# Will this change to a Trainium2 kernel pass its check?

The kernel runs 3 model parts in a row (ditl, mixerb, mamba370) on the 8 cores of one Trainium2 chip. It is written with Tile and Bass and kept as a source tree under src/, which a build step joins into one file. The check builds it, runs it in the instruction-level simulator with the race detector on, and compares the outputs with a reference. The source before the change passes.

## The change

~~~diff
--- a/src/common/mlp.py
+++ b/src/common/mlp.py
@@ -18,10 +18,10 @@
         last = max(m for m in range(len(made)) if banks[m] // 2 == pair)
         sec.free(made[last], prog.banks.pair(pair))
     return made
-def down_parts(prog, sec, w, hid, part, made, groups, whole=None, free=()):
+def down_parts(prog, sec, w, hid, part, made, groups, whole=None, free=(), hidden=None):
     nc, pe, act, dve = prog.nc, prog.pe, prog.act, prog.dve
     last = hid.shape[1] - 1
-    for m in range(last + 1):
+    for m in hidden or range(last + 1):
         pe.after(made[m] if made else None)
         for i, (bank, tiles) in enumerate(groups):
             if m == 0 and i < len(free):
@@ -31,6 +31,7 @@
                 inst = nc.tensor.matmul(out[:, k * N : (k + 1) * N], w[:, m, ft * 128 : (ft + 1) * 128], hid[:, m, :],
                                         start=m == 0 and k == 0, stop=m == last, skip_group_check=True)
             if m < last:
+                sec.hold(pe, prog.banks.pair(bank // 2))
                 continue
             ready = pe.up(inst)
             src = out[:, 0 : len(tiles) * N].rearrange("p (f r t) -> p f r t", f=len(tiles), r=8)
--- a/src/ditl/ffn.py
+++ b/src/ditl/ffn.py
@@ -1,5 +1,5 @@
 from concourse import mybir
-from src.common import tables, warm
+from src.common import tables
 from src.common.mlp import down_parts, up_gelu
 from src.common.elementwise import along
 from src.ditl.config import B_UP, FT, OWN
@@ -9,18 +9,18 @@
     sb, h2, hid = prog.sb, prog.sb("h2_all_" + half), prog.sb("hid_" + half)
     with prog.section("ffn_up_" + half) as sec:
         tables.load(prog, "gelu")
-        if half == "b":
-            warm.keep(prog, sec, DOWN[0][0], 10)
         up_gelu(prog, sec, sb("w_up"), [h2[:, :, ft, :] for ft in range(FT)], hid, sb("col_a")[:, B_UP : B_UP + 4], UP_BANKS)
         if half == "a":
             tables.load(prog, "exp")
         sec.hold(prog.act, hid, sb("col_a"))
         sec.hold(prog.pe, h2)
-def down(prog, half):
+def down(prog, half, name="", hidden=None):
     nc, sb, pool = prog.nc, prog.sb, prog.pool
     hid, x1 = sb("hid_" + half), sb("x1_" + half)
-    with prog.section("ffn_down_" + half) as sec:
-        down_parts(prog, sec, sb("w_dn"), hid, sb("part_" + half), None, DOWN)
+    with prog.section(f"ffn_down_{half}{name}") as sec:
+        down_parts(prog, sec, sb("w_dn"), hid, sb("part_" + half), None, DOWN, hidden=hidden)
+        if hidden and hidden[-1] < 3:
+            return
         m = pool.up(nc.gpsimd.tensor_tensor(x1[:], x1[:], along(sb("gated")[:, 1, :], OWN), ALU.add))
         sec.free(m, x1, sb("gated"))
 
--- a/src/ditl/proj.py
+++ b/src/ditl/proj.py
@@ -32,5 +32,5 @@
             ready = dve.up(nc.vector.tensor_tensor(x1[:, tiles, :], x1[:, tiles, :], sb("xoT")[:, tiles, own], ALU.add))
         sec.free(ready, prog.banks.pair(0))
         norm2.normalize(prog, sec, half, m, ready)
-        warm.keep(prog, sec, WARM_BANK, 4)
+        warm.keep(prog, sec, WARM_BANK, 2 if half == "b" else 4)
 
--- a/src/mixerb/block.py
+++ b/src/mixerb/block.py
@@ -1,8 +1,8 @@
 from src.mixerb import channel_mix, channel_norm, rows, token_mix
 def run(prog, block, every):
     with prog.section(f"block{block}") as sec:
-        ready, counted = rows.normalize(prog, sec, block, every)
-        mixed = token_mix.mix(prog, sec, block, every, ready, counted)
+        ready, counted, read = rows.normalize(prog, sec, block, every)
+        mixed = token_mix.mix(prog, sec, block, every, ready, counted, read)
         normed, copied = channel_norm.normalize(prog, sec, block, mixed)
         channel_mix.run(prog, sec, block, normed, copied)
 
--- a/src/mixerb/rows.py
+++ b/src/mixerb/rows.py
@@ -9,11 +9,12 @@
     nc, sb, pe, act, dve = prog.nc, prog.sb, prog.pe, prog.act, prog.dve
     st, h, xn, gain = sb("row_stats"), sb("ht"), sb("xn"), sb(f"g_t{block}")
     tables.load(prog, "gelu")
-    warm.keep(prog, sec, WARM_ROWS, 16 if block else 8)
-    counted = columns(prog, sec)
+    if block:
+        warm.keep(prog, sec, WARM_ROWS, 14)
     x = [prog.banks.b16(b)[:, 0:D] for b in ROW_BANKS]
     turned = [pe.up(turn_tile(prog, prog.banks.b16(ROW_BANKS[j]), [every], j)) for j in range(2)]
-    warm.keep(prog, sec, WARM_ROWS, 5)
+    counted = columns(prog, sec)
+    warm.keep(prog, sec, WARM_ROWS, 2)
     dve.after(counted)
     shifted = dve.up(nc.vector.scalar_tensor_tensor(st[:, SHIFT : SHIFT + 2], st[:, MEAN : MEAN + 2], -1.0, st[:, RSTD : RSTD + 2], ALU.mult, ALU.mult))
     dve.after(turned[0])
@@ -27,7 +28,7 @@
     sec.hold(pe, every, sb("ident"))
     sec.hold(act, xn, st)
     sec.hold(dve, xn, st, h, gain)
-    return ready, counted
+    return ready, counted, (m, on_act)
 def columns(prog, sec):
     nc, sb, pe, dve = prog.nc, prog.sb, prog.pe, prog.dve
     out, row = prog.banks.f32(STAT_BANK), sb("stat_all")
--- a/src/mixerb/token_mix.py
+++ b/src/mixerb/token_mix.py
@@ -1,18 +1,20 @@
 from concourse import mybir
 from src.common import tables
-from src.mixerb.config import B_T, B_TD, B_TU, HALF, W1_BANK, X1_PAIRS
+from src.mixerb.config import B_T, B_TU, HALF, W1_BANK, X1_PAIRS
 ACTF = mybir.ActivationFunctionType
-def mix(prog, sec, block, every, ready, free):
+def mix(prog, sec, block, every, ready, free, read):
     nc, sb, banks = prog.nc, prog.sb, prog.banks
     pe, act = prog.pe, prog.act
-    h, u, tu, td, line, ones, w1 = sb("ht"), sb("u"), sb(f"tu{block}"), sb(f"td{block}"), sb("rows"), sb("ones_row"), sb("w1")
-    sec.hold(pe, h, tu, td, line, ones, u, w1, every, sb("ident"))
+    h, u, tu, td, line, w1 = sb("ht"), sb("u"), sb(f"tu{block}"), sb(f"td{block}"), sb("rows"), sb("w1")
+    sec.hold(pe, h, tu, td, line, u, w1, every, sb("ident"))
     made = []
     pe.after(free)
     for m in range(3):
         for n in range(2):
             b = B_T[block] + n * HALF
             nc.tensor.matmul(banks.wide(m, HALF)[:, n, :], w1[:, block, m * 128 : (m + 1) * 128], line[0:1, b : b + HALF], start=True, stop=False)
+    pe.after(*read)
+    residual(prog, every, 0)
     for m in range(3):
         for j in range(2):
             pe.after(ready[j] if m == 0 else None)
@@ -25,23 +27,25 @@
                                                 bias=sb("col_b")[:, b : b + 1])))
     tables.load(prog, "exp")
     sec.hold(act, sb("col_b"), u)
+    pe.after(made[0])
+    residual(prog, every, 1)
     parts = [(j, n, banks.wide(X1_PAIRS[j], HALF)[:, n, :]) for j in range(2) for n in range(2)]
-    for j, n, out in parts:
-        pe.after(made[0] if j else None)
-        first = B_TD[block] + j * 128
-        nc.tensor.matmul(out, line[0:1, first : first + 128], ones[0:1, 0:HALF], start=True, stop=False)
-        for ft in range(3):
-            for q in range(4):
-                nc.tensor.matmul(out[32 * q : 32 * q + 32, ft * 128 : (ft + 1) * 128], every[:, 4 * j + q, 3 * n + ft, :], sb("ident")[:],
-                                 start=False, stop=False)
     mixed = []
     for m in range(3):
         pe.after(made[m])
         for j, n, out in parts:
-            inst = nc.tensor.matmul(out, td[:, m, j * 128 : (j + 1) * 128], u[:, m, n * HALF : (n + 1) * HALF], start=False, stop=m == 2)
+            inst = nc.tensor.matmul(out, td[:, m, j * 128 : (j + 1) * 128], u[:, m, n * HALF : (n + 1) * HALF], start=False, stop=m == 2,
+                                    skip_group_check=True)
             if m == 2 and n == 1:
                 mixed.append(pe.up(inst))
     return mixed
+def residual(prog, every, j):
+    for n in range(2):
+        out = prog.banks.wide(X1_PAIRS[j], HALF)[:, n, :]
+        for ft in range(3):
+            for q in range(4):
+                prog.nc.tensor.matmul(out[32 * q : 32 * q + 32, ft * 128 : (ft + 1) * 128], every[:, 4 * j + q, 3 * n + ft, :], prog.sb("ident")[:],
+                                      start=ft == 0, stop=False, skip_group_check=True)
 def sums_of_up(prog, block):
     nc, sb, pe, act, w1 = prog.nc, prog.sb, prog.pe, prog.act, prog.sb("w1")
     tu, out = sb(f"tu{block}"), prog.banks.f32(W1_BANK)[0:1, 0:384]
--- a/src/schedule.py
+++ b/src/schedule.py
@@ -62,12 +62,13 @@
     ffn.down(prog, "b")
     exchange.scatter("part_b", sb("part_b"))
     ffn.up(prog, "a")
+    ffn.down(prog, "a", "0", (0, 1))
     finish.finish(prog, "b")
     exchange.gather("y0_b", sb("y0_b")[:, 0:6, :])
     enter.stats(prog, 0, sb("y0_b"))
     exchange.gather_rows("stat0", sb("stat_row"))
     token_mix.sums_of_up(prog, 0)
-    ffn.down(prog, "a")
+    ffn.down(prog, "a", "1", (2, 3))
     exchange.let_pass("y0_all_b")
     exchange.gather("y0_rest", sb("y0_b")[:, 6:8, :])
     exchange.scatter("part_a", sb("part_a"))
~~~

## Review

The diff drops the line/ones bias matmul for X1 in token_mix.mix and moves the residual transposes of j = 0 ahead, with start set at ft == 0 for each quarter q. The file named in that hunk is opened first: which matmuls opened the banks before, and which banks and biases does the rest of the file name?

~~~text
$ cat -n src/mixerb/token_mix.py | sed -n '1,70p'
1	from concourse import mybir
2	from src.common import tables
3	from src.mixerb.config import B_T, B_TD, B_TU, HALF, W1_BANK, X1_PAIRS
4	ACTF = mybir.ActivationFunctionType
5	def mix(prog, sec, block, every, ready, free):
6	    nc, sb, banks = prog.nc, prog.sb, prog.banks
7	    pe, act = prog.pe, prog.act
8	    h, u, tu, td, line, ones, w1 = sb("ht"), sb("u"), sb(f"tu{block}"), sb(f"td{block}"), sb("rows"), sb("ones_row"), sb("w1")
9	    sec.hold(pe, h, tu, td, line, ones, u, w1, every, sb("ident"))
10	    made = []
11	    pe.after(free)
12	    for m in range(3):
13	        for n in range(2):
14	            b = B_T[block] + n * HALF
15	            nc.tensor.matmul(banks.wide(m, HALF)[:, n, :], w1[:, block, m * 128 : (m + 1) * 128], line[0:1, b : b + HALF], start=True, stop=False)
16	    for m in range(3):
17	        for j in range(2):
18	            pe.after(ready[j] if m == 0 else None)
19	            for n in range(2):
20	                inst = nc.tensor.matmul(banks.wide(m, HALF)[:, n, :], tu[:, j, m * 128 : (m + 1) * 128], h[:, j, n * HALF : (n + 1) * HALF],
21	                                        start=False, stop=j == 1)
22	        act.after(pe.up(inst))
23	        b = B_TU[block] + m
24	        made.append(act.up(nc.scalar.activation(u[:, m, :].rearrange("p (n f) -> p n f", n=2), banks.wide(m, HALF), ACTF.Gelu_apprx_tanh,
25	                                                bias=sb("col_b")[:, b : b + 1])))
26	    tables.load(prog, "exp")
27	    sec.hold(act, sb("col_b"), u)
28	    parts = [(j, n, banks.wide(X1_PAIRS[j], HALF)[:, n, :]) for j in range(2) for n in range(2)]
29	    for j, n, out in parts:
30	        pe.after(made[0] if j else None)
31	        first = B_TD[block] + j * 128
32	        nc.tensor.matmul(out, line[0:1, first : first + 128], ones[0:1, 0:HALF], start=True, stop=False)
33	        for ft in range(3):
34	            for q in range(4):
35	                nc.tensor.matmul(out[32 * q : 32 * q + 32, ft * 128 : (ft + 1) * 128], every[:, 4 * j + q, 3 * n + ft, :], sb("ident")[:],
36	                                 start=False, stop=False)
37	    mixed = []
38	    for m in range(3):
39	        pe.after(made[m])
40	        for j, n, out in parts:
41	            inst = nc.tensor.matmul(out, td[:, m, j * 128 : (j + 1) * 128], u[:, m, n * HALF : (n + 1) * HALF], start=False, stop=m == 2)
42	            if m == 2 and n == 1:
43	                mixed.append(pe.up(inst))
44	    return mixed
45	def sums_of_up(prog, block):
46	    nc, sb, pe, act, w1 = prog.nc, prog.sb, prog.pe, prog.act, prog.sb("w1")
47	    tu, out = sb(f"tu{block}"), prog.banks.f32(W1_BANK)[0:1, 0:384]
48	    with prog.section(f"w_tu_sums{block}") as sec:
49	        for j in range(2):
50	            inst = nc.tensor.matmul(out, sb("ones")[:, 0:1], tu[:, j, :], start=j == 0, stop=j == 1)
51	        m = pe.up(inst)
52	        sec.free(m, tu, sb("ones"))
53	        act.after(m)
54	        m = act.up(nc.scalar.copy(w1[:, block, :], out))
55	        sec.free(m, w1, prog.banks.pair(W1_BANK // 2))
~~~

Old line 32 opened each X1 bank with the B_TD bias, start=True; the file's banks are wide(m), X1_PAIRS and W1_BANK. The diff removes the bias and lets residual open the X1 pair of j = 0 before the Gelu and that of j = 1 after made[0]. Which pairs are X1_PAIRS and the neighbouring ROW, STAT, WARM and W1 banks, and who else uses them or B_TD?

~~~text
$ grep -rnE 'B_TD|X1_PAIRS|W1_BANK|WARM_ROWS|ROW_BANKS|STAT_BANK|WARM_BANK|_BANKS? =|DOWN\b|DOWN =|_PAIRS? =|ones_row' src
src/ditl/norm1.py:6:WARM_BANK = 4
src/ditl/norm1.py:36:        warm.keep(prog, sec, WARM_BANK, 3)
src/ditl/norm1.py:43:                warm.keep(prog, sec, WARM_BANK, 4)
src/ditl/proj.py:8:BANKS, WARM_BANK = (0, 1), 5
src/ditl/proj.py:35:        warm.keep(prog, sec, WARM_BANK, 4)
src/ditl/mix.py:3:O_BANKS, T_BANK = (4, 5), 6
src/ditl/mod.py:4:BANK, COND_BANK = 6, 4
src/ditl/mod.py:13:        m = pe.up(nc.tensor.matmul(col, row[:], sb("ones_row")[0:1, 0:1], start=True, stop=True))
src/ditl/mod.py:14:        sec.free(m, row, sb("ones_row"))
src/ditl/attention.py:4:S_BANKS, PT_BANKS = (0, 1, 2), (3, 7)
src/ditl/ffn.py:7:UP_BANKS, DOWN = (0, 1, 2, 3), ((4, (0, 1)), (5, (2, 3)), (6, (4, 5)), (7, (6, 7)))
src/ditl/ffn.py:13:            warm.keep(prog, sec, DOWN[0][0], 10)
src/ditl/ffn.py:23:        down_parts(prog, sec, sb("w_dn"), hid, sb("part_" + half), None, DOWN)
src/ditl/qkv.py:6:Q_BANK, K_BANK, V_BANK = 4, 7, 6
src/ditl/qkv.py:7:WARM_BANK = 5
src/ditl/qkv.py:30:        warm.keep(prog, sec, WARM_BANK, 6)
src/ditl/qkv.py:52:        nc.tensor.matmul(out, sb("ones_row")[0:1, 0:128], sb("b_v")[:], start=True, stop=False)
src/ditl/qkv.py:56:    sec.free(m, hT, sb("w_v"), sb("b_v"), sb("ones_row"), prog.banks.pair(V_BANK // 2))
src/mixerb/sums.py:5:from src.mixerb.config import B_DN, FT, OWN, SUM_BANK, WARM_BANK
src/mixerb/sums.py:16:        warm.keep(prog, sec, WARM_BANK, 14 if block == 0 else 18)
src/mixerb/config.py:7:B_TD, B_T = (128, 384), (640, 1408)
src/mixerb/config.py:9:ROW_BANKS, STAT_BANK, X1_PAIRS, TURN_BANKS = (6, 7), 5, (3, 0), (2, 3)
src/mixerb/config.py:10:W1_BANK = 5
src/mixerb/config.py:11:ENTER_BANKS = (0, 3)
src/mixerb/config.py:12:WARM_ROWS = 0
src/mixerb/config.py:13:WARM_BANK = 4
src/mixerb/config.py:14:UP_BANKS, SUM_BANK = (4, 5, 6), 2
src/mixerb/config.py:15:DOWN = ((7, (0, 1)), (0, (2, 3)), (1, (4,)), (4, (5,)))
src/mixerb/output.py:2:from src.mixerb.config import ROW_BANKS
src/mixerb/output.py:6:        turn_rows(prog, sec, [prog.sb("y1_all")], rows, ROW_BANKS, (prog.act, prog.dve))
src/mixerb/rows.py:4:from src.mixerb.config import FT, ROW_BANKS, STAT_BANK, WARM_ROWS
src/mixerb/rows.py:12:    warm.keep(prog, sec, WARM_ROWS, 16 if block else 8)
src/mixerb/rows.py:14:    x = [prog.banks.b16(b)[:, 0:D] for b in ROW_BANKS]
src/mixerb/rows.py:15:    turned = [pe.up(turn_tile(prog, prog.banks.b16(ROW_BANKS[j]), [every], j)) for j in range(2)]
src/mixerb/rows.py:16:    warm.keep(prog, sec, WARM_ROWS, 5)
src/mixerb/rows.py:33:    out, row = prog.banks.f32(STAT_BANK), sb("stat_all")
src/mixerb/channel_norm.py:4:from src.mixerb.config import B_C, EPS, FT, G_C, HALF, MEAN, RSTD, SHIFT, TURN_BANKS, VAR, WARM_BANK, X1_PAIRS
src/mixerb/channel_norm.py:10:    wide = [banks.wide(p, HALF) for p in X1_PAIRS]
src/mixerb/channel_norm.py:27:    warm.keep(prog, sec, WARM_BANK, 14)
src/mixerb/loads.py:2:from src.mixerb.config import B_T, B_TD
(61 lines in all)
~~~

The output gave X1_PAIRS (3, 0), ROW_BANKS (6, 7), W1_BANK and STAT_BANK 5, and in src/ditl/ffn.py DOWN banks 4 to 7, though loads.py still imports B_TD. Between the halves ffn_down_a0 and ffn_down_a1 the diff leaves sums_of_up(0), which writes bank 5. Where are banks.pair, section, hold, free and after defined?

~~~text
$ grep -rnE 'def (section|hold|free|after|up|pair|f32|wide|b16|keep|let_pass|finish|stats|down|take|wait|load|close|__enter__|__exit__)\b|class ' src
src/ditl/norm1.py:11:    def stats(j):
src/ditl/mix.py:5:class Mixer:
src/ditl/finish.py:8:def finish(prog, half):
src/ditl/ffn.py:8:def up(prog, half):
src/ditl/ffn.py:19:def down(prog, half):
src/mixerb/enter.py:3:def stats(prog, block, x):
src/common/warm.py:5:def keep(prog, sec, bank, n):
src/common/arena.py:16:class Arena:
src/common/banks.py:4:class Banks:
src/common/banks.py:7:    def pair(self, i):
src/common/banks.py:9:    def f32(self, bank):
src/common/banks.py:11:    def b16(self, bank):
src/common/banks.py:13:    def wide(self, i, cols):
src/common/stream.py:2:class Queue:
src/common/stream.py:8:class Stream:
src/common/tables.py:2:def load(prog, name):
src/common/lanes.py:3:class Lane:
src/common/lanes.py:7:    def up(self, inst):
src/common/lanes.py:11:    def after(self, *marks):
src/common/lanes.py:15:class Section:
src/common/lanes.py:18:    def __enter__(self):
src/common/lanes.py:24:    def free(self, mark, *tensors):
src/common/lanes.py:26:    def hold(self, lane, *tensors):
src/common/lanes.py:30:    def __exit__(self, kind, value, trace):
src/common/exchange.py:2:class Exchange:
src/common/exchange.py:23:    def let_pass(self, buffer):
src/common/program.py:9:class Program:
src/common/program.py:20:    def section(self, name):
src/mamba370/norm.py:6:def stats(prog):
src/mamba370/out.py:21:def finish(prog):
src/build.py:43:class Module:
src/build.py:112:            self.edit(n.lineno, line.index(n.name.encode(), line.index(b"class " if isinstance(n, ast.ClassDef) else b"def ", n.col_offset) + 4), n.name, self.prefix + n.name)
src/build.py:158:def load(name):
~~~

The list placed Lane and Section in src/common/lanes.py, with free and hold at lines 24 and 26, but did not show how two sections on a bank are ordered. Open: the bank 5 clash, and the hold now inside the loop of down_parts. What do hold and the exit of a section do with a bank pair?

~~~text
$ cat -n src/common/lanes.py | sed -n '1,60p'
1	from concourse import mybir
2	ENGINES = ("pe", "act", "dve", "pool")
3	class Lane:
4	    def __init__(self, tc, name, engine):
5	        self.name, self.eng, self.n = name, engine, 0
6	        self.sem = tc.alloc_semaphore("lane_" + name)
7	    def up(self, inst):
8	        inst.then_inc(self.sem, 1)
9	        self.n += 1
10	        return (self, self.n)
11	    def after(self, *marks):
12	        for m in marks:
13	            if m is not None:
14	                self.eng.wait_ge(m[0].sem, m[1])
15	class Section:
16	    def __init__(self, prog, name):
17	        self.prog, self.name, self.done, self.held = prog, name, {}, []
18	    def __enter__(self):
19	        for lane in self.prog.lanes:
20	            lane.n = 0
21	        self.guard = self.prog.tc.tile_critical(name=self.name, done=self.done)
22	        self.guard.__enter__()
23	        return self
24	    def free(self, mark, *tensors):
25	        self.done.setdefault((mark[0].sem, mark[1]), []).extend(t[:] for t in tensors)
26	    def hold(self, lane, *tensors):
27	        self.held.append((lane, tensors))
28	    def loaded(self, sem, count, *tensors):
29	        self.done.setdefault((sem, count), []).extend(t[:] for t in tensors)
30	    def __exit__(self, kind, value, trace):
31	        if kind is None:
32	            for lane, tensors in [h for h in self.held if h[0].n]:
33	                self.free((lane, lane.n), *tensors)
34	            for lane in self.prog.lanes:
35	                if lane.n:
36	                    self.done.setdefault((lane.sem, lane.n), [])
37	        return self.guard.__exit__(kind, value, trace)
38	def make_lanes(tc):
39	    nc = tc.nc
40	    return [Lane(tc, n, e) for n, e in zip(ENGINES, (nc.tensor, nc.scalar, nc.vector, nc.gpsimd))]
~~~

Lines 45-55 of token_mix.py showed sums_of_up(0) start a matmul on bank 5, and the diff to src/schedule.py leaves it between the two parts of down a. The hunk is opened in full. What runs from ffn.down("b") to the second part of a?

~~~text
$ cat -n src/schedule.py | sed -n '22,100p'
22	        mod.first(prog)
23	        prog.exchange.gather("mod_a", prog.sb("mod_mine_a"))
24	        load_own(prog)
25	        load_ditl(prog)
26	        ditl(prog)
27	        mixer(prog)
28	        mamba(prog)
29	def load_ditl(prog):
30	    vec = prog.sb("vec_b")
31	    vectors = vector_rows(vec, mixerb_loads.vectors(prog.ins)) + mamba_loads.vectors(prog, vec)
32	    prog.stream.run("loads_ditl", ditl_loads.rest(prog) + mixerb_loads.rows(prog) + [(vec, vectors)])
33	def load_own(prog):
34	    vec = prog.sb("vec_b")
35	    prog.read_rank("pool")
36	    loads = ditl_loads.sliced(prog, consts.dram(prog.nc)) + [(vec, mamba_loads.own_taps(prog, vec))]
37	    prog.stream.run("loads_own", loads, "pool")
38	def load_later(prog):
39	    prog.read_rank("sp")
40	    loads = mixerb_loads.block(prog, 1) + mamba_loads.all_of(prog) + mamba_loads.own_values(prog)
41	    prog.stream.run("loads_later", loads, after=prog.sb("y0_all_b"))
42	def ditl(prog):
43	    sb, exchange = prog.sb, prog.exchange
44	    consts.columns(prog, "m", 7)
45	    consts.columns(prog, "a", 7)
46	    mod.add_ones(prog)
47	    norm1.normalize(prog)
48	    qkv.project(prog)
49	    attention.attend(prog)
50	    exchange.gather("mod_b", sb("mod_mine_b"))
51	    for half in "ba":
52	        exchange.scatter("mix_" + half, sb("mixT_" + half))
53	    mod.add_rest(prog)
54	    own.biases(prog)
55	    consts.later(prog)
56	    for half in "ba":
57	        proj.project(prog, half)
58	        exchange.gather("h2_" + half, sb("h2_" + half))
59	    consts.columns(prog, "b", 7)
60	    prog.stream.run("loads_block0", mixerb_loads.block(prog, 0), after=sb("h2_all_b"))
61	    ffn.up(prog, "b")
62	    ffn.down(prog, "b")
63	    exchange.scatter("part_b", sb("part_b"))
64	    ffn.up(prog, "a")
65	    finish.finish(prog, "b")
66	    exchange.gather("y0_b", sb("y0_b")[:, 0:6, :])
67	    enter.stats(prog, 0, sb("y0_b"))
68	    exchange.gather_rows("stat0", sb("stat_row"))
69	    token_mix.sums_of_up(prog, 0)
70	    ffn.down(prog, "a")
71	    exchange.let_pass("y0_all_b")
72	    exchange.gather("y0_rest", sb("y0_b")[:, 6:8, :])
73	    exchange.scatter("part_a", sb("part_a"))
74	def mixer(prog):
75	    sb, exchange = prog.sb, prog.exchange
76	    load_later(prog)
77	    block.run(prog, 0, sb("y0_all_b"))
78	    exchange.scatter("partm0", sb("partm0"))
79	    finish.finish(prog, "a")
80	    output.store(prog, "b")
81	    token_mix.sums_of_up(prog, 1)
82	    sums.add(prog, 0, sb("x2_own"))
83	    exchange.gather("x2", sb("x2_own"))
84	    enter.stats(prog, 1, sb("x2_own"))
85	    exchange.gather_rows("stat1", sb("stat_row"))
86	    exchange.let_pass("x2_all")
87	    exchange.gather("y0_a", sb("y0_a"))
88	    mamba_setup.diagonals(prog)
89	    block.run(prog, 1, sb("x2_all"))
90	    exchange.scatter("partm1", sb("partm1"))
91	    output.store(prog, "a")
92	    sums.add(prog, 1, sb("y1"))
93	    exchange.gather("y1", sb("y1"))
94	    mamba_norm.stats(prog)
95	    exchange.gather_rows("rms", sb("rms_row"))
96	    mamba_norm.fold_gain(prog)
97	def mamba(prog):
98	    mamba_layer.run(prog)
99	    prog.exchange.scatter("partu", prog.sb("partu"))
100	    mixerb_output.store(prog)
~~~

schedule.py lines 65-70 and lanes.py lines 30-36 answered: sums_of_up(0) stays between the parts, and exit keeps a hold just where lane.n is nonzero, while down_parts ups pe after the continue. Part 0 may thus release nothing. Where in the library is tile_critical defined?

~~~text
$ grep -rnE 'tile_critical|critical.*done|done.*critical|never (freed|released|done)|not (released|listed|in done)|done=' lib/concourse
(library or docs, not printed)
~~~

The grep placed the definition of tile_critical at line 849 of tile_rust.pyi in lib/concourse, but the printed lines did not tell what an empty done does. That page is read from the definition on: what happens to a section whose done names no semaphore?

~~~text
$ cat -n lib/concourse/tile_rust.pyi | sed -n '846,924p'
(library or docs, not printed)
~~~

Line 32 of lanes.py makes the hold added in down_parts depend on an up of pe in the same section. The function in src/common/mlp.py is opened whole: where does pe.up stand against the continue, and how wide is the written region of bank 5?

~~~text
$ cat -n src/common/mlp.py | sed -n '1,52p'
1	from concourse import mybir
2	ACTF = mybir.ActivationFunctionType
3	N = 256
4	def up_gelu(prog, sec, w, tiles, hid, bias, banks, ready=None, free=()):
5	    nc, pe, act = prog.nc, prog.pe, prog.act
6	    made = []
7	    for m in range(hid.shape[1]):
8	        out = prog.banks.f32(banks[m])[:, 0:N]
9	        pe.after(free[m] if m < len(free) else None)
10	        for k, tile in enumerate(tiles):
11	            if ready and m == 0:
12	                pe.after(ready[k])
13	            inst = nc.tensor.matmul(out, w[:, k, m * 128 : (m + 1) * 128], tile, start=k == 0, stop=k == len(tiles) - 1)
14	        act.after(pe.up(inst))
15	        made.append(act.up(nc.scalar.activation(hid[:, m, :], out, ACTF.Gelu_apprx_tanh, bias=bias[:, m : m + 1])))
16	    sec.hold(pe, w)
17	    for i, pair in enumerate(sorted({b // 2 for b in banks})):
18	        last = max(m for m in range(len(made)) if banks[m] // 2 == pair)
19	        sec.free(made[last], prog.banks.pair(pair))
20	    return made
21	def down_parts(prog, sec, w, hid, part, made, groups, whole=None, free=()):
22	    nc, pe, act, dve = prog.nc, prog.pe, prog.act, prog.dve
23	    last = hid.shape[1] - 1
24	    for m in range(last + 1):
25	        pe.after(made[m] if made else None)
26	        for i, (bank, tiles) in enumerate(groups):
27	            if m == 0 and i < len(free):
28	                pe.after(free[i])
29	            out = prog.banks.f32(bank)
30	            for k, ft in enumerate(tiles):
31	                inst = nc.tensor.matmul(out[:, k * N : (k + 1) * N], w[:, m, ft * 128 : (ft + 1) * 128], hid[:, m, :],
32	                                        start=m == 0 and k == 0, stop=m == last, skip_group_check=True)
33	            if m < last:
34	                continue
35	            ready = pe.up(inst)
36	            src = out[:, 0 : len(tiles) * N].rearrange("p (f r t) -> p f r t", f=len(tiles), r=8)
37	            dst = part[:, :, tiles[0] : tiles[-1] + 1, :].rearrange("p r f t -> p f r t")
38	            lane = (dve, act)[i % 2]
39	            lane.after(ready)
40	            lane.up(nc.vector.tensor_copy(dst, src) if lane is dve else nc.scalar.copy(dst, src))
41	            sec.hold(lane, prog.banks.pair(bank // 2), whole or part)
42	    sec.hold(pe, w, hid)
~~~

The stub gave the signature of tile_critical with done optional, and no rule for an empty one. mlp.py lines 33-35 showed pe.up after the continue, so lane.n likely stays 0 in part 0; N is 256. The stub does not settle the rule: do the docs state how done, missing tensors or an empty dict are treated?

~~~text
$ grep -rnE 'done( dict|=|`)|`done|tile_critical.*(without|empty|drain|release)|empty done' docs
(library or docs, not printed)
~~~

The search pointed to programming-models/02-tile.md, lines 118 to 160: where done= omits a tensor written in the context, the drains stay in place with a warning. The exact rule decides whether the empty done of part 0 refuses, races or drains safely. Which cases in lines 116-170 apply to a section with no increment and no listed tile?

~~~text
$ cat -n docs/trainium-docs/programming-models/02-tile.md | sed -n '116,170p'
(library or docs, not printed)
~~~

Lines 147-160 of 02-tile.md showed that a section whose done= omits a tensor written in the context keeps its drains, with a warning, so part 0 is likely ordered. Bank 5 stays open. How does the simulator treat sums_of_up's start=True on a bank with an open group and skip_group_check?

~~~text
$ grep -rnE 'skip_group_check|pending_zero|zero_region|pending group|group_check|accumulation group' lib/concourse/bass_interp.py
(nothing)
~~~

bass_interp.py gave no match, so those lines did not show how a start on an open group is treated. In sums_of_up and down_parts, bank 5 comes from banks.f32(5), in token_mix.py line 47 and mlp.py line 29. Where in the library is skip_group_check applied?

~~~text
$ grep -rnE 'skip_group_check *[:?)]|skip_group_check (=|is|skips|disables)|not skip_group_check|pending.?zero|(open|pending|unfinished|started).{0,30}(accumulation|matmul|psum) group' lib/concourse
(library or docs, not printed)
~~~

The stubs list the flag skip_group_check but do not show how it is enforced, so a build refusal stays open, as do the drain entry waits of part 0 and the use of B_TD in loads.py. Read lines do show bank 5 rewritten between the two parts of down a. Does the check report wrong values, or does another fault stop it first?

## Verdict

1. The change splits ffn.down("a") in src/schedule.py around lines 65-70: hidden blocks 0 and 1 are accumulated before finish("b"), blocks 2 and 3 after sums_of_up(0). Before, one section did all four.
2. ffn.py line 7 gives DOWN bank 5 with tiles 2 and 3. With N = 256 (mlp.py lines 3 and 31), they cover columns 0 to 511 of banks.f32(5), all unfinished after part 0.
3. token_mix.py lines 47-50 write banks.f32(W1_BANK)[0:1, 0:384] with start=True; config.py line 10 sets W1_BANK = 5. Both sections access the same bank, so Tile likely keeps traced order: part 0, sums, part 1.
4. Part 1 starts at m = 2, so start is False. In partition 0, columns 0 to 383 of bank 5, part 1 then adds to the sums of w_tu instead of the contribution of blocks 0 and 1, and part_a is likely wrong there.
5. The new hold in part 0 is dropped: pe.up follows the continue (mlp.py lines 33-35), and lanes.py line 32 skips a lane with n = 0. By 02-tile.md line 160 the drains stay where done= omits a tensor written in the context, so a race is unlikely. A deadlock from the drains' entry waits was not excluded.
6. Open: the group check on an unskipped start, and B_TD's removal, which may cancel in a later norm. Bank 5 weighs most: wrong values.

Forecast: wrong values.

## The check

~~~text
tile_stack_ditl_mixerb_mamba370.py: 56 modules, 1780 lines
Relative error of output 0 in the simulator: 6.875e-02
Relative error of output 1 in the simulator: 8.248e-02
Relative error of output 2 in the simulator: 9.090e-02
E   AssertionError: relative error 6.875099e-02 > 2e-2 in output 0
E   assert 0.0687509875495674 < 0.02
1 failed
~~~

## Finding the cause

The check answered with relative errors 6.875e-02, 8.248e-02 and 9.090e-02 against a limit of 2e-2, so no earlier fault stopped it. Those lines do not name bank 5 or the dropped B_TD bias. Which bank accesses do the sections between the two parts make?

~~~text
$ grep -rnE 'banks\.(f32|b16|wide|pair)\(|turn_tile\(|warm\.keep\(' src
src/ditl/norm1.py:36:        warm.keep(prog, sec, WARM_BANK, 3)
src/ditl/norm1.py:41:                inst = nc.tensor.transpose(prog.banks.b16(ft // 2)[:, c : c + 128], xh[:, j, ft * 128 : (ft + 1) * 128], sb("ident")[:])
src/ditl/norm1.py:43:                warm.keep(prog, sec, WARM_BANK, 4)
src/ditl/norm1.py:46:        sec.free(pe.up(inst), xh, sb("ident"), prog.banks.pair(0), prog.banks.pair(1))
src/ditl/proj.py:19:            out = prog.banks.f32(BANKS[b])
src/ditl/proj.py:27:            att = prog.banks.f32(BANKS[b])[:, 0:128].rearrange("p (f t) -> p f t", f=4)
src/ditl/proj.py:33:        sec.free(ready, prog.banks.pair(0))
src/ditl/proj.py:35:        warm.keep(prog, sec, WARM_BANK, 2 if half == "b" else 4)
src/ditl/mix.py:13:        out = prog.banks.f32(O_BANKS[tile % 2])
src/ditl/mix.py:37:        turned = prog.banks.b16(T_BANK)[:, 0:128]
src/ditl/mod.py:8:    w, cond, mine, ps = sb("w_mod_" + part), sb("cond"), sb("mod_mine_" + part), prog.banks.f32(BANK)
src/ditl/mod.py:12:        row, col = sb("cond_in"), prog.banks.f32(COND_BANK)[:, 0:1]
src/ditl/mod.py:17:        sec.free(m, prog.banks.pair(COND_BANK // 2))
src/ditl/mod.py:26:    sec.free(m, mine, prog.banks.pair(BANK // 2))
src/ditl/own.py:9:    xo, xoT, bank = sb("xo"), sb("xoT"), prog.banks.b16(BANK)
src/ditl/finish.py:11:    out = prog.banks.f32(BANK)[:, 0 : FT * OWN]
src/ditl/finish.py:18:        sec.free(m, prog.banks.pair(BANK // 2))
src/ditl/attention.py:20:            prob, bank = sb(f"prob{u % 4}"), banks.b16(PT_BANKS[u % 2])
src/ditl/attention.py:41:        sec.hold(dve, banks.pair(1), banks.pair(3), banks.pair(2))
src/ditl/attention.py:46:    scores, neg_max = prog.banks.f32(S_BANKS[u % 3]), st[:, NEG_MAX + u : NEG_MAX + u + 1]
src/ditl/qkv.py:19:            src = banks.b16(ft // 2)[:, ft % 2 * 512 : (ft % 2 + 1) * 512]
src/ditl/qkv.py:26:        sec.free(made[3], banks.pair(0))
src/ditl/qkv.py:27:        sec.free(made[1], banks.pair(0))
src/ditl/qkv.py:28:        sec.free(made[7], banks.pair(1))
src/ditl/qkv.py:29:        sec.free(made[5], banks.pair(1))
src/ditl/qkv.py:30:        warm.keep(prog, sec, WARM_BANK, 6)
src/ditl/qkv.py:31:        q, k = banks.f32(Q_BANK), banks.f32(K_BANK)
src/ditl/qkv.py:43:        sec.free(m, sb("kT"), sb("mod"), col, banks.pair(K_BANK // 2))
src/ditl/qkv.py:46:        sec.free(m, sb("qT"), sb("mod"), col, banks.pair(Q_BANK // 2))
src/ditl/qkv.py:49:    hT, v = sb("hT"), prog.banks.f32(V_BANK)
src/ditl/qkv.py:56:    sec.free(m, hT, sb("w_v"), sb("b_v"), sb("ones_row"), prog.banks.pair(V_BANK // 2))
src/ditl/qkv.py:60:    return prog.dve.up(prog.nc.vector.tensor_copy(prog.sb("val")[:].rearrange("p j c -> p (j c)"), prog.banks.f32(V_BANK)))
src/mixerb/sums.py:10:    bank = prog.banks.f32(SUM_BANK)[:, 0 : FT * OWN]
src/mixerb/sums.py:16:        warm.keep(prog, sec, WARM_BANK, 14 if block == 0 else 18)
src/mixerb/sums.py:21:        sec.free(m, out, prog.banks.pair(SUM_BANK // 2), sb("col_b"))
src/mixerb/rows.py:13:        warm.keep(prog, sec, WARM_ROWS, 14)
src/mixerb/rows.py:14:    x = [prog.banks.b16(b)[:, 0:D] for b in ROW_BANKS]
src/mixerb/rows.py:15:    turned = [pe.up(turn_tile(prog, prog.banks.b16(ROW_BANKS[j]), [every], j)) for j in range(2)]
src/mixerb/rows.py:17:    warm.keep(prog, sec, WARM_ROWS, 2)
src/mixerb/rows.py:34:    out, row = prog.banks.f32(STAT_BANK), sb("stat_all")
(94 lines in all)
~~~

The schedule puts finish.finish and enter.stats between the two parts beside sums_of_up, and what they write to PSUM has not been read. The enter module comes first, since it likely imports ENTER_BANKS (0, 3). Which banks does enter.stats write, and does any of them lie in 4 to 7?

~~~text
$ cat -n src/mixerb/enter.py | sed -n '1,50p'
1	from src.common.own_norm import layer_stats
2	from src.mixerb.config import ENTER_BANKS, EPS, FT
3	def stats(prog, block, x):
4	    row = prog.sb("stat_row")
5	    with prog.section(f"enter{block}") as sec:
6	        mean, root = layer_stats(prog, sec, x[:, 0:FT, :], row[:], EPS, ENTER_BANKS)
7	        sec.free(mean, row, x)
8	        sec.free(root, row)
9	        sec.hold(prog.pe, x)
~~~

The finish section of half b also runs between part 0 and part 1 of half a, and line 8 of src/ditl/finish.py is where it is defined. Does it write any PSUM bank, or does it run on SBUF tiles alone?

~~~text
$ cat -n src/ditl/finish.py | sed -n '1,45p'
1	from concourse import mybir
2	from src.common.elementwise import along
3	from src.common.partials import add_up
4	from src.ditl.config import FT, GATE2, OWN
5	from src.ditl.mod import view
6	ALU = mybir.AluOpType
7	BANK = 0
8	def finish(prog, half):
9	    nc, sb, dve = prog.nc, prog.sb, prog.dve
10	    parts, x1, y0, mod = sb("part_all_" + half), sb("x1_" + half), sb("y0_" + half), view(prog)
11	    out = prog.banks.f32(BANK)[:, 0 : FT * OWN]
12	    with prog.section("fin_" + half) as sec:
13	        m = add_up(prog, out, parts[:].rearrange("p s f t -> p s (f t)"))
14	        sec.free(m, parts, sb("ident"))
15	        dve.after(m)
16	        ff = out.rearrange("p (f t) -> p f t", f=FT)
17	        m = dve.up(nc.vector.tensor_tensor(sb("cen")[:], ff, along(mod[:, GATE2, :], OWN), ALU.mult))
18	        sec.free(m, prog.banks.pair(BANK // 2))
19	        dve.after(m)
20	        m = dve.up(nc.vector.tensor_tensor(y0[:], sb("cen")[:], x1[:], ALU.add))
21	        sec.free(m, y0, x1, sb("mod"), sb("cen"))
~~~

loads.py still imports B_TD while token_mix.py no longer adds it. The errors may come partly from that bias. Does loads.py still load a token-mix down bias into the row of biases?

~~~text
$ cat -n src/mixerb/loads.py | sed -n '1,50p'
1	from src.common.loading import matrix
2	from src.mixerb.config import B_T, B_TD
3	def vectors(ins):
4	    out = []
5	    for i in (0, 1):
6	        out += [(ins[f"mixerb_g_c{i}"], 12 * i, 6), (ins[f"mixerb_b_c{i}"], 12 * i + 6, 6)]
7	        out += [(ins[f"mixerb_b_c{i}up"], 24 + 3 * i, 3), (ins[f"mixerb_b_c{i}down"], 30 + 6 * i, 6)]
8	        out += [(ins[f"mixerb_b_tu{i}"], 42 + 3 * i, 3)]
9	    return out
10	def block(prog, i):
11	    sb, ins = prog.sb, prog.ins
12	    out = [(sb(f"g_t{i}"), [(sb(f"g_t{i}")[:], ins[f"mixerb_g_t{i}"][:].partition_broadcast(128))])]
13	    keys = (("tu", f"w_tu{i}"), ("td", f"w_td{i}"), ("cu", f"w_c{i}up"), ("cd", f"w_c{i}down"))
14	    return out + [matrix(sb(f"{name}{i}"), ins["mixerb_" + key][:, :]) for name, key in keys]
15	def rows(prog):
16	    sb, ins = prog.sb, prog.ins
17	    parts = [(B_TD[i], 256, f"mixerb_b_td{i}") for i in (0, 1)] + [(B_T[i], 768, f"mixerb_b_t{i}") for i in (0, 1)]
18	    return [(sb("rows"), [(sb("rows")[0:1, at : at + n], ins[name][:].unsqueeze(0)) for at, n, name in parts])]
19	def spec():
20	    cores = ("core_a", "core_b", "hbm")
21	    out = {}
22	    for i in (0, 1):
23	        out |= {f"mixerb_w_c{i}up": (None, cores), f"mixerb_b_c{i}up": (cores,), f"mixerb_w_c{i}down": (cores, None)}
24	    return out
~~~

loads.py line 17 still loads mixerb_b_td into the rows tile at B_TD, while the printed hunk of token_mix.py stopped adding it; finish and enter use banks 0 and 3. Whether that bias matters for the outputs depends on the channel stage. Does channel_norm add the bias itself?

~~~text
$ cat -n src/mixerb/channel_norm.py | sed -n '1,60p'
1	from concourse import mybir
2	from src.common import tables, warm
3	from src.common.norms import inverse_root, root_and_shift, stats_from
4	from src.mixerb.config import B_C, EPS, FT, G_C, HALF, MEAN, RSTD, SHIFT, TURN_BANKS, VAR, WARM_BANK, X1_PAIRS
5	ALU, ACTF = mybir.AluOpType, mybir.ActivationFunctionType
6	def normalize(prog, sec, block, mixed):
7	    nc, sb, banks = prog.nc, prog.sb, prog.banks
8	    pe, act, dve = prog.pe, prog.act, prog.dve
9	    x1, xc, hc, st, col = sb("x1m"), sb("xc"), sb("hc"), sb("stat3"), sb("col_b")
10	    wide = [banks.wide(p, HALF) for p in X1_PAIRS]
11	    halves = lambda t, j: t[:, j, :].rearrange("p (n f) -> p n f", n=2)
12	    stats = []
13	    for j in range(2):
14	        dve.after(mixed[j])
15	        stats.append(stats_from(prog, [wide[j][:, 0, :], wide[j][:, 1, :]], st[:, j, :]))
16	        if j == 0:
17	            s = st[:, 0, :]
18	            root = inverse_root(prog, s[:, RSTD : RSTD + 1], s[:, VAR : VAR + 1], EPS, stats[0])
19	    shift = root_and_shift(prog, st[:, 1, :], EPS)
20	    dve.after(root)
21	    normed = [dve.up(nc.vector.tensor_scalar(halves(xc, 0), wide[0], s[:, MEAN : MEAN + 1], s[:, RSTD : RSTD + 1], ALU.subtract, ALU.mult))]
22	    copied = [dve.up(nc.vector.tensor_copy(halves(x1, 0), wide[0]))]
23	    s = st[:, 1, :]
24	    act.after(shift)
25	    normed.append(act.up(nc.scalar.activation(halves(xc, 1), wide[1], ACTF.Identity, bias=s[:, SHIFT : SHIFT + 1], scale=s[:, RSTD : RSTD + 1])))
26	    tables.load(prog, "gelu")
27	    warm.keep(prog, sec, WARM_BANK, 14)
28	    for j in range(2):
29	        pe.after(normed[j])
30	        for ft in range(FT):
31	            c = ft % 3 * 256 + j * 128
32	            inst = nc.tensor.transpose(banks.b16(TURN_BANKS[ft // 3])[:, c : c + 128], xc[:, j, ft * 128 : (ft + 1) * 128], sb("ident")[:])
33	            if ft == 2:
34	                half = pe.up(inst)
35	        whole = pe.up(inst)
36	    made = []
37	    for ft in range(FT):
38	        src = banks.b16(TURN_BANKS[ft // 3])[:, ft % 3 * 256 : (ft % 3 + 1) * 256]
39	        gain, bias = col[:, G_C[block] + ft : G_C[block] + ft + 1], col[:, B_C[block] + ft : B_C[block] + ft + 1]
40	        dve.after(half if ft == 0 else whole if ft == 3 else None)
41	        made.append(dve.up(nc.vector.tensor_scalar(hc[:, ft, :], src, gain, bias, ALU.mult, ALU.add)))
42	    dve.after(normed[1])
43	    copied.append(dve.up(nc.vector.tensor_copy(halves(x1, 1), wide[1])))
44	    sec.hold(pe, xc, sb("ident"))
45	    sec.hold(dve, xc, hc, col, x1, st, *banks.pairs)
46	    sec.hold(act, xc, st, sb("eps"), *banks.pairs)
47	    return made, copied
~~~

The reference is the authority on where the token bias enters. How does reference.py use the token-mix down bias b_td, and how are its test values made?

~~~text
$ grep -rnE 'b_td|b_t[^a-z]|def |std|mean\(' reference.py
12:def _draw(key, shape, scale, shift):
16:def setup_inputs():
36:        "mixerb_b_t0": _draw(ks[19], (768,), 0.1, 0.0),
40:        "mixerb_b_td0": _draw(ks[23], (256,), 0.1, 0.0),
48:        "mixerb_b_t1": _draw(ks[31], (768,), 0.1, 0.0),
52:        "mixerb_b_td1": _draw(ks[35], (256,), 0.1, 0.0),
72:def _ln(v, gain, bias, eps):
73:    c = v - jnp.mean(v, axis=-1, keepdims=True)
74:    return c * jax.lax.rsqrt(jnp.mean(c * c, axis=-1, keepdims=True) + eps) * gain + bias
77:def _rms(v, gain, eps):
78:    return v * jax.lax.rsqrt(jnp.mean(v * v, axis=-1, keepdims=True) + eps) * gain
81:def _ditl(x, cond, w_mod, b_mod, w_q, b_q, w_k, b_k, w_v, b_v, w_o, b_o, w_up, b_up, w_down, b_down):
100:def _mixerb(x, g_t0, b_t0, w_tu0, b_tu0, w_td0, b_td0, g_c0, b_c0, w_c0up, b_c0up, w_c0down, b_c0down, g_t1, b_t1, w_tu1, b_tu1, w_td1, b_td1, g_c1, b_c1, w_c1up, b_c1up, w_c1down, b_c1down):
101:    x, g_t0, b_t0, w_tu0, b_tu0, w_td0, b_td0, g_c0, b_c0, w_c0up, b_c0up, w_c0down, b_c0down, g_t1, b_t1, w_tu1, b_tu1, w_td1, b_td1, g_c1, b_c1, w_c1up, b_c1up, w_c1down, b_c1down = (a.astype(jnp.float32) for a in (x, g_t0, b_t0, w_tu0, b_tu0, w_td0, b_td0, g_c0, b_c0, w_c0up, b_c0up, w_c0down, b_c0down, g_t1, b_
102:    h = _ln(x, g_t0, b_t0, 1e-06).T
104:    x = x + (h @ w_td0 + b_td0).T
110:    h = _ln(x, g_t1, b_t1, 1e-06).T
112:    x = x + (h @ w_td1 + b_td1).T
121:def _mamba370(x, g_a, w_z, w_u, taps, dt_bias, a_log, skip, w_dt, g_o, w_o):
143:def reference(ditl_x, ditl_cond, ditl_w_mod, ditl_b_mod, ditl_w_q, ditl_b_q, ditl_w_k, ditl_b_k, ditl_w_v, ditl_b_v, ditl_w_o, ditl_b_o, ditl_w_up, ditl_b_up, ditl_w_down, ditl_b_down, mixerb_g_t0, mixerb_b_t0, mixerb_w_tu0, mixerb_b_tu0, mixerb_w_td0, mixerb_b_td0, mixerb_g_c0, mixerb_b_c0, mixerb_w_c0up, mixerb_b
145:    y1 = _mixerb(y0[256:, :768], mixerb_g_t0, mixerb_b_t0, mixerb_w_tu0, mixerb_b_tu0, mixerb_w_td0, mixerb_b_td0, mixerb_g_c0, mixerb_b_c0, mixerb_w_c0up, mixerb_b_c0up, mixerb_w_c0down, mixerb_b_c0down, mixerb_g_t1, mixerb_b_t1, mixerb_w_tu1, mixerb_b_tu1, mixerb_w_td1, mixerb_b_td1, mixerb_g_c1, mixerb_b_c1, mix
~~~

The reader of the down bias may lie outside token_mix.py. Is there any line left in src/ that reads B_TD beside loads.py and config.py?

~~~text
$ grep -rnE 'B_TD|b_td|"rows"|W1_BANK|ENTER_BANKS' src
src/mixerb/config.py:7:B_TD, B_T = (128, 384), (640, 1408)
src/mixerb/config.py:10:W1_BANK = 5
src/mixerb/config.py:11:ENTER_BANKS = (0, 3)
src/mixerb/enter.py:2:from src.mixerb.config import ENTER_BANKS, EPS, FT
src/mixerb/enter.py:6:        mean, root = layer_stats(prog, sec, x[:, 0:FT, :], row[:], EPS, ENTER_BANKS)
src/mixerb/loads.py:2:from src.mixerb.config import B_T, B_TD
src/mixerb/loads.py:17:    parts = [(B_TD[i], 256, f"mixerb_b_td{i}") for i in (0, 1)] + [(B_T[i], 768, f"mixerb_b_t{i}") for i in (0, 1)]
src/mixerb/loads.py:18:    return [(sb("rows"), [(sb("rows")[0:1, at : at + n], ins[name][:].unsqueeze(0)) for at, n, name in parts])]
src/mixerb/token_mix.py:3:from src.mixerb.config import B_T, B_TU, HALF, W1_BANK, X1_PAIRS
src/mixerb/token_mix.py:8:    h, u, tu, td, line, w1 = sb("ht"), sb("u"), sb(f"tu{block}"), sb(f"td{block}"), sb("rows"), sb("w1")
src/mixerb/token_mix.py:51:    tu, out = sb(f"tu{block}"), prog.banks.f32(W1_BANK)[0:1, 0:384]
src/mixerb/token_mix.py:59:        sec.free(m, w1, prog.banks.pair(W1_BANK // 2))
src/common/memory_map.py:23:_put("rows", [1, 2176], BF16, "boot", "sum1")
~~~

The complete list for B_TD in src/ shows no adder of the down bias left: config.py, loads.py, and no use in token_mix.py; reference.py lines 40, 52, 104 and 112 draw it with scale 0.1 and add it. Does memory_map.py still keep ones_row placed until block 1, so that the bias can return?

~~~text
$ grep -rnE ones_row src
src/ditl/mod.py:13:        m = pe.up(nc.tensor.matmul(col, row[:], sb("ones_row")[0:1, 0:1], start=True, stop=True))
src/ditl/mod.py:14:        sec.free(m, row, sb("ones_row"))
src/ditl/qkv.py:52:        nc.tensor.matmul(out, sb("ones_row")[0:1, 0:128], sb("b_v")[:], start=True, stop=False)
src/ditl/qkv.py:56:    sec.free(m, hT, sb("w_v"), sb("b_v"), sb("ones_row"), prog.banks.pair(V_BANK // 2))
src/common/memory_map.py:29:_put("ones_row", [1, 512], BF16, "boot", "end")
src/common/consts.py:21:        for name in ("ones_row", "one", "one_row"):
~~~

config.py line 9 gives X1_PAIRS (3, 0), and the changed token_mix.py no longer opens these banks with a bias. Where do residual and its two calls stand, and which lines hold the start flags?

~~~text
$ cat -n src/mixerb/token_mix.py | sed -n '1,60p'
1	from concourse import mybir
2	from src.common import tables
3	from src.mixerb.config import B_T, B_TU, HALF, W1_BANK, X1_PAIRS
4	ACTF = mybir.ActivationFunctionType
5	def mix(prog, sec, block, every, ready, free, read):
6	    nc, sb, banks = prog.nc, prog.sb, prog.banks
7	    pe, act = prog.pe, prog.act
8	    h, u, tu, td, line, w1 = sb("ht"), sb("u"), sb(f"tu{block}"), sb(f"td{block}"), sb("rows"), sb("w1")
9	    sec.hold(pe, h, tu, td, line, u, w1, every, sb("ident"))
10	    made = []
11	    pe.after(free)
12	    for m in range(3):
13	        for n in range(2):
14	            b = B_T[block] + n * HALF
15	            nc.tensor.matmul(banks.wide(m, HALF)[:, n, :], w1[:, block, m * 128 : (m + 1) * 128], line[0:1, b : b + HALF], start=True, stop=False)
16	    pe.after(*read)
17	    residual(prog, every, 0)
18	    for m in range(3):
19	        for j in range(2):
20	            pe.after(ready[j] if m == 0 else None)
21	            for n in range(2):
22	                inst = nc.tensor.matmul(banks.wide(m, HALF)[:, n, :], tu[:, j, m * 128 : (m + 1) * 128], h[:, j, n * HALF : (n + 1) * HALF],
23	                                        start=False, stop=j == 1)
24	        act.after(pe.up(inst))
25	        b = B_TU[block] + m
26	        made.append(act.up(nc.scalar.activation(u[:, m, :].rearrange("p (n f) -> p n f", n=2), banks.wide(m, HALF), ACTF.Gelu_apprx_tanh,
27	                                                bias=sb("col_b")[:, b : b + 1])))
28	    tables.load(prog, "exp")
29	    sec.hold(act, sb("col_b"), u)
30	    pe.after(made[0])
31	    residual(prog, every, 1)
32	    parts = [(j, n, banks.wide(X1_PAIRS[j], HALF)[:, n, :]) for j in range(2) for n in range(2)]
33	    mixed = []
34	    for m in range(3):
35	        pe.after(made[m])
36	        for j, n, out in parts:
37	            inst = nc.tensor.matmul(out, td[:, m, j * 128 : (j + 1) * 128], u[:, m, n * HALF : (n + 1) * HALF], start=False, stop=m == 2,
38	                                    skip_group_check=True)
39	            if m == 2 and n == 1:
40	                mixed.append(pe.up(inst))
41	    return mixed
42	def residual(prog, every, j):
43	    for n in range(2):
44	        out = prog.banks.wide(X1_PAIRS[j], HALF)[:, n, :]
45	        for ft in range(3):
46	            for q in range(4):
47	                prog.nc.tensor.matmul(out[32 * q : 32 * q + 32, ft * 128 : (ft + 1) * 128], every[:, 4 * j + q, 3 * n + ft, :], prog.sb("ident")[:],
48	                                      start=ft == 0, stop=False, skip_group_check=True)
49	def sums_of_up(prog, block):
50	    nc, sb, pe, act, w1 = prog.nc, prog.sb, prog.pe, prog.act, prog.sb("w1")
51	    tu, out = sb(f"tu{block}"), prog.banks.f32(W1_BANK)[0:1, 0:384]
52	    with prog.section(f"w_tu_sums{block}") as sec:
53	        for j in range(2):
54	            inst = nc.tensor.matmul(out, sb("ones")[:, 0:1], tu[:, j, :], start=j == 0, stop=j == 1)
55	        m = pe.up(inst)
56	        sec.free(m, tu, sb("ones"))
57	        act.after(m)
58	        m = act.up(nc.scalar.copy(w1[:, block, :], out))
59	        sec.free(m, w1, prog.banks.pair(W1_BANK // 2))
~~~

memory_map.py line 29 keeps ones_row from boot to end, so the bias row can return, and the current lines show the start flags at line 48 and the sums at line 51. Two causes of wrong values were read: the bank 5 clash and the lost down bias. Does curing both bring each output below 2e-2?

The message reports relative errors of 6.875e-02, 8.248e-02 and 9.090e-02 against 2e-2. Two parts of the change bring wrong values. First, schedule.py now runs sums_of_up(0) between ffn.down("a") parts 0 and 1. It writes partition 0, columns 0 to 383 of bank 5 (W1_BANK), where part 0 has left unfinished sums of tiles 2 and 3; part 1 then adds to the overwritten row. Second, token_mix.mix dropped the matmul that added B_TD, although reference.py lines 104 and 112 add b_td0 and b_td1, drawn with scale 0.1, and no line in src/ adds them now. The patch moves W1_BANK to bank 2 and opens each X1 bank with the bias again, inside residual, with the group check back on.

~~~diff
--- a/src/mixerb/config.py
+++ b/src/mixerb/config.py
@@ -7,7 +7,7 @@
 B_TD, B_T = (128, 384), (640, 1408)
 MEAN, VAR, RSTD, SHIFT = 12, 13, 14, 16
 ROW_BANKS, STAT_BANK, X1_PAIRS, TURN_BANKS = (6, 7), 5, (3, 0), (2, 3)
-W1_BANK = 5
+W1_BANK = 2
 ENTER_BANKS = (0, 3)
 WARM_ROWS = 0
 WARM_BANK = 4
--- a/src/mixerb/token_mix.py
+++ b/src/mixerb/token_mix.py
@@ -1,12 +1,12 @@
 from concourse import mybir
 from src.common import tables
-from src.mixerb.config import B_T, B_TU, HALF, W1_BANK, X1_PAIRS
+from src.mixerb.config import B_T, B_TD, B_TU, HALF, W1_BANK, X1_PAIRS
 ACTF = mybir.ActivationFunctionType
 def mix(prog, sec, block, every, ready, free, read):
     nc, sb, banks = prog.nc, prog.sb, prog.banks
     pe, act = prog.pe, prog.act
     h, u, tu, td, line, w1 = sb("ht"), sb("u"), sb(f"tu{block}"), sb(f"td{block}"), sb("rows"), sb("w1")
-    sec.hold(pe, h, tu, td, line, u, w1, every, sb("ident"))
+    sec.hold(pe, h, tu, td, line, sb("ones_row"), u, w1, every, sb("ident"))
     made = []
     pe.after(free)
     for m in range(3):
@@ -14,7 +14,7 @@
             b = B_T[block] + n * HALF
             nc.tensor.matmul(banks.wide(m, HALF)[:, n, :], w1[:, block, m * 128 : (m + 1) * 128], line[0:1, b : b + HALF], start=True, stop=False)
     pe.after(*read)
-    residual(prog, every, 0)
+    residual(prog, block, every, 0)
     for m in range(3):
         for j in range(2):
             pe.after(ready[j] if m == 0 else None)
@@ -28,24 +28,25 @@
     tables.load(prog, "exp")
     sec.hold(act, sb("col_b"), u)
     pe.after(made[0])
-    residual(prog, every, 1)
+    residual(prog, block, every, 1)
     parts = [(j, n, banks.wide(X1_PAIRS[j], HALF)[:, n, :]) for j in range(2) for n in range(2)]
     mixed = []
     for m in range(3):
         pe.after(made[m])
         for j, n, out in parts:
-            inst = nc.tensor.matmul(out, td[:, m, j * 128 : (j + 1) * 128], u[:, m, n * HALF : (n + 1) * HALF], start=False, stop=m == 2,
-                                    skip_group_check=True)
+            inst = nc.tensor.matmul(out, td[:, m, j * 128 : (j + 1) * 128], u[:, m, n * HALF : (n + 1) * HALF], start=False, stop=m == 2)
             if m == 2 and n == 1:
                 mixed.append(pe.up(inst))
     return mixed
-def residual(prog, every, j):
+def residual(prog, block, every, j):
+    first = B_TD[block] + j * 128
     for n in range(2):
         out = prog.banks.wide(X1_PAIRS[j], HALF)[:, n, :]
+        prog.nc.tensor.matmul(out, prog.sb("rows")[0:1, first : first + 128], prog.sb("ones_row")[0:1, 0:HALF], start=True, stop=False)
         for ft in range(3):
             for q in range(4):
                 prog.nc.tensor.matmul(out[32 * q : 32 * q + 32, ft * 128 : (ft + 1) * 128], every[:, 4 * j + q, 3 * n + ft, :], prog.sb("ident")[:],
-                                      start=ft == 0, stop=False, skip_group_check=True)
+                                      start=False, stop=False)
 def sums_of_up(prog, block):
     nc, sb, pe, act, w1 = prog.nc, prog.sb, prog.pe, prog.act, prog.sb("w1")
     tu, out = sb(f"tu{block}"), prog.banks.f32(W1_BANK)[0:1, 0:384]
~~~

The three outputs likely return below 2e-2, since bank 5 is no longer rewritten between the parts and the down bias is back in X1. The drained part 0 section likely stays a warning; the remaining risk is a wait on pair 1 that was not read.

~~~text
tile_stack_ditl_mixerb_mamba370.py: 56 modules, 1781 lines
Relative error of output 0 in the simulator: 2.312e-03
Relative error of output 1 in the simulator: 5.176e-03
Relative error of output 2 in the simulator: 6.714e-03
1 passed
~~~

## Why

The changed schedule.py ran token_mix.sums_of_up(0) between the two parts of ffn.down for half a. With W1_BANK = 5 it wrote, with start=True, into the bank where part 0 had left unfinished sums of tiles 2 and 3; part 1 went on with start False. The change also dropped the B_TD matmul, though reference.py adds b_td0 and b_td1. One patch set W1_BANK to 2, restored that bias and removed the new skip_group_check flags in token_mix.py; it passed. The runs do not isolate these parts, but in reference.py line 145 these biases enter after y0, so their loss cannot explain an error in y0. In the source before and the passing version, sums_of_up(0) wrote no bank holding unfinished half-a down sums and X1 received its bias; in the failing version neither held.

Read before the verdict: src/mixerb/token_mix.py:1-70, src/common/lanes.py:1-60, src/schedule.py:22-100, lib/concourse/tile_rust.pyi:846-924, src/common/mlp.py:1-52, docs/trainium-docs/programming-models/02-tile.md:116-170.
